# Will this change to a Trainium2 kernel pass its check?

The kernel runs 3 model parts in a row (ditl, mixerb, mamba370) on the 8 cores of one Trainium2 chip. It is written with Tile and Bass and kept as a source tree under src/, which a build step joins into one file. The check builds it, runs it in the instruction-level simulator with the race detector on, and compares the outputs with a reference. The source before the change passes.

## The change

~~~diff
--- a/src/ditl/norm2.py
+++ b/src/ditl/norm2.py
@@ -4,12 +4,16 @@
 def statistics(k, c, half, bs):
     g = lambda n: getattr(k.t, n + str(half))
     ownernorm.stats(k, c, g("nss")[:], g("nvar")[:], g("nrs")[:], k.t.blk4[:].rearrange("p q b -> p (q b)"), bs)
-def emit(k, c, half, bs, bt):
-    t, p = k.t, k.pe
+def scaled(k, c, half, bs):
+    t = k.t
     g = lambda n: getattr(t, n + str(half))
     k.dve.wait_ge(*c.rows_norm)
     ownernorm.scaled(k, c, g("x1")[:], g("nrs")[:], t.mrows[:, SCALE2, :], t.mrows[:, SHIFT2, :], g("h2c")[:], g("h2n")[:], bs)
-    p.wait_ge(k.DVE, c.dve)
+    c.h2n = c.dve
+def leave(k, c, half, bt):
+    t, p = k.t, k.pe
+    g = lambda n: getattr(t, n + str(half))
+    p.wait_ge(k.DVE, c.h2n)
     p.wait_ge(*c.bank[bt])
     for f in range(2):
         mm = p.transpose(bf16(k, bt)[:, f * 128:f * 128 + 128], g("h2n")[:, f * 128:f * 128 + 128], t.id[:])
--- a/src/schedule.py
+++ b/src/schedule.py
@@ -104,7 +104,8 @@
     mod.along_rows(k, c, mod.SCALE2, 6)
     c.rows_norm = (k.ACT, c.act)
     norm2.statistics(k, c, 1, 2)
-    norm2.emit(k, c, 1, 2, 5)
+    norm2.scaled(k, c, 1, 2)
+    norm2.leave(k, c, 1, 5)
     attention.prepare(k, c, 0)
     oproj.own_rows(k, c, 0, 5)
     oproj.prepare(k, c, 0, 5, c.pe, c.rows1)
@@ -133,10 +134,10 @@
             mfold.bias(k, c, 0, 5)
             mfold.gain(k, c, 0)
             oproj.owner(k, c, 0, 6)
+            warm.spin(k, c, 4, 0)
             norm2.statistics(k, c, 0, 2)
-            norm2.emit(k, c, 0, 2, 7)
+            norm2.scaled(k, c, 0, 2)
             finish.prepare(k, c, 0)
-            mfold.token_rows(k, c, 1, 5)
         else:
             mlp.down(k, c, 0, 0, c.hid0, (2, 3))
             mfold.bias(k, c, 1, 5)
@@ -144,7 +145,10 @@
         token_mix.emit(k, c, b, full, arrival, x_first=b == 1)
         if b == 1:
             exchange.await_credits(k, "rows")
-        warm.spin(k, c, 7, 2)
+        if b == 0:
+            norm2.leave(k, c, 0, 2)
+            mfold.token_rows(k, c, 1, 3)
+        warm.spin(k, c, 3 + 4 * b, 2)
         channel_norm.emit(k, c, b)
         warm.spin(k, c, 2, 2)
         channel_mlp.emit(k, c, b)
@@ -155,6 +159,7 @@
             mlp.down(k, c, 0, 1, c.hid0, (4, 5))
             bfold.vectors(k, c, 2)
             bfold.diagonals(k, c)
+            warm.spin(k, c, 4, 2)
         channel_mlp.owner(k, c, b, 3)
         if b == 0:
             k.pool.wait_ge(k.PE, c.pe)
~~~

## Review

The change splits norm2.emit into scaled and leave, moves leave and mfold.token_rows of the mixer's first block behind token_mix.emit and onto other banks, adds two warm.spin calls and shortens a third for block 0. What order does src/schedule.py emit around both halves, and which banks do the neighbours use?

~~~text
$ cat -n src/schedule.py | sed -n '70,149p'
70	    mod.send(k, c, t.mineA, t.mA, t.vcolA[:, dcfg.BMA:dcfg.BMA + 2], 4, at, "modA")
71	    warm.spin(k, c, 3, 7)
72	    norm1.scale(k, c, 2, g + 1, None)
73	    norm1.scale(k, c, 3, g + 2, k.act)
74	    norm1.copy_on_dve(k, c, 2)
75	    mod.columns(k, c, dcfg.L_VB, t.vrowB[:], t.vcolB[:, 0:22], 5)
76	    c.vcolB = c.dve
77	    warm.spin(k, c, 4, 7)
78	    norm1.modulate(k, c)
79	    qkv.keys_and_queries(k, c)
80	    qkv.values(k, c, (0,))
81	    attention.scores(k, c, 1)
82	    qkv.values(k, c, (1, 2, 3))
83	    attention.weigh(k, c, 1, second_modulation, qkv.copy_values)
84	    oproj.project(k, c, 1, 0, 5, (0, 1))
85	    oproj.project(k, c, 1, 1, 4, (2, 3))
86	def second_modulation(k, c):
87	    t = k.t
88	    mod.product(k, c, t.wmB, 4, dcfg.L_WMB, 0)
89	    c.mod_read = c.pe
90	    mod.columns(k, c, dcfg.L_WMB, t.vrowB2[:], t.vcolB[:, 22:26], 1)
91	    k.dve.wait_ge(k.DVE, c.dve)
92	    mod.send(k, c, t.mineB, t.mB, t.vcolB[:, dcfg.BMB:dcfg.BMB + 4], 0, c.mod_read, "modB")
93	def ditl_back(k, c):
94	    bfold.constants(k, c)
95	    oproj.own_rows(k, c, 1, 7)
96	    own = c.pe
97	    qkv.queries(k, c)
98	    mod.gathered(k, c)
99	    warm.spin(k, c, 2, 0)
100	    mod.along_rows(k, c, mod.GATE1, 1)
101	    c.rows1 = (k.ACT, c.act)
102	    oproj.prepare(k, c, 1, 7, own, c.rows1)
103	    oproj.owner(k, c, 1, 4)
104	    mod.along_rows(k, c, mod.SCALE2, 6)
105	    c.rows_norm = (k.ACT, c.act)
106	    norm2.statistics(k, c, 1, 2)
107	    norm2.emit(k, c, 1, 2, 5)
108	    attention.prepare(k, c, 0)
109	    oproj.own_rows(k, c, 0, 5)
110	    oproj.prepare(k, c, 0, 5, c.pe, c.rows1)
111	    mod.along_rows(k, c, mod.GATE2, 6)
112	    c.rows2 = (k.ACT, c.act)
113	    finish.prepare(k, c, 1)
114	    attention.transposes(k, c)
115	    warm.spin(k, c, 5, 5)
116	    mlp.up(k, c, 1, (2, 3))
117	    hid = c.hid
118	    attention.results(k, c, 0)
119	    mlp.down(k, c, 1, 0, hid, (0, 1))
120	    mlp.down(k, c, 1, 1, hid, (4, 5))
121	    mfold.columns(k, c, 6)
122	    mfold.token_rows(k, c, 0, 2)
123	    oproj.project(k, c, 0, 0, 7, (2, 3))
124	    oproj.project(k, c, 0, 1, 7, (2, 3))
125	    finish.emit(k, c, 1, 1)
126	def mixer(k, c):
127	    t = k.t
128	    x, sums, full, arrival = t.y01[:96, :], t.yss1[:96, :], t.y0f1, k.X.y01
129	    for b in mcfg.BLOCKS:
130	        token_norm.emit(k, c, b, x, sums, 3)
131	        if b == 0:
132	            finish.send(k, c, 1)
133	            mfold.bias(k, c, 0, 5)
134	            mfold.gain(k, c, 0)
135	            oproj.owner(k, c, 0, 6)
136	            norm2.statistics(k, c, 0, 2)
137	            norm2.emit(k, c, 0, 2, 7)
138	            finish.prepare(k, c, 0)
139	            mfold.token_rows(k, c, 1, 5)
140	        else:
141	            mlp.down(k, c, 0, 0, c.hid0, (2, 3))
142	            mfold.bias(k, c, 1, 5)
143	            mfold.gain(k, c, 1)
144	        token_mix.emit(k, c, b, full, arrival, x_first=b == 1)
145	        if b == 1:
146	            exchange.await_credits(k, "rows")
147	        warm.spin(k, c, 7, 2)
148	        channel_norm.emit(k, c, b)
149	        warm.spin(k, c, 2, 2)
~~~

The old order ran norm2.emit on bank 7 and mfold.token_rows on bank 5 before token_mix.emit. What stands in the remaining lines of src/schedule.py, after channel_norm.emit?

~~~text
$ cat -n src/schedule.py | sed -n '148,200p'
148	        channel_norm.emit(k, c, b)
149	        warm.spin(k, c, 2, 2)
150	        channel_mlp.emit(k, c, b)
151	        if b == 0:
152	            mlp.up(k, c, 0, (4, 5))
153	            c.hid0 = c.hid
154	        else:
155	            mlp.down(k, c, 0, 1, c.hid0, (4, 5))
156	            bfold.vectors(k, c, 2)
157	            bfold.diagonals(k, c)
158	        channel_mlp.owner(k, c, b, 3)
159	        if b == 0:
160	            k.pool.wait_ge(k.PE, c.pe)
161	            exchange.credit(k, "rows")
162	        x, sums = getattr(t, f"xn{b}")[:], getattr(t, f"xss{b}")[:]
163	        full, arrival = (t.xA, t.y1f)[b], getattr(k.X, f"xn{b}")
164	        if b == 0:
165	            channel_mlp.send(k, c, b, full)
166	    return x
167	def while_norm_travels(k, c):
168	    channel_mlp.send(k, c, 1, k.t.y1f)
169	def filler(k, c):
170	    finish.emit(k, c, 0, 5)
171	    finish.send(k, c, 0)
~~~

The earlier lines did not show src/ditl/norm2.py itself, whose function is split by the change. Which statements of emit come after the transposes, who reads h2n and the bank, and which counters does it set?

~~~text
$ cat -n src/ditl/norm2.py | sed -n '1,40p'
1	from src.common import exchange, ownernorm
2	from src.common.kit import bf16
3	from src.ditl.modulation import SCALE2, SHIFT2
4	def statistics(k, c, half, bs):
5	    g = lambda n: getattr(k.t, n + str(half))
6	    ownernorm.stats(k, c, g("nss")[:], g("nvar")[:], g("nrs")[:], k.t.blk4[:].rearrange("p q b -> p (q b)"), bs)
7	def emit(k, c, half, bs, bt):
8	    t, p = k.t, k.pe
9	    g = lambda n: getattr(t, n + str(half))
10	    k.dve.wait_ge(*c.rows_norm)
11	    ownernorm.scaled(k, c, g("x1")[:], g("nrs")[:], t.mrows[:, SCALE2, :], t.mrows[:, SHIFT2, :], g("h2c")[:], g("h2n")[:], bs)
12	    p.wait_ge(k.DVE, c.dve)
13	    p.wait_ge(*c.bank[bt])
14	    for f in range(2):
15	        mm = p.transpose(bf16(k, bt)[:, f * 128:f * 128 + 128], g("h2n")[:, f * 128:f * 128 + 128], t.id[:])
16	    mm.then_inc(k.PE, 1)
17	    c.pe += 1
18	    k.act.wait_ge(k.PE, c.pe)
19	    k.act.copy(g("h2T")[:].rearrange("p (q f) s -> p f q s", f=2), bf16(k, bt, 256).rearrange("p (f q s) -> p f q s", f=2, q=4)).then_inc(k.ACT, 1)
20	    c.act += 1
21	    c.bank[bt] = (k.ACT, c.act)
22	    k.pool.wait_ge(k.ACT, c.act)
23	    exchange.gather_slots(k, c, g("h2")[:], g("h2T")[:].rearrange("p j s -> p (j s)"), f"h2{half}")
~~~

norm2.py line 13 waits c.bank[bt] and line 21 sets it. The schedule lines name token_mix, mfold, warm, channel_norm and finish without their files' contents. Which folders of src/ are the mixer-side files in?

~~~text
$ wc -l src/*
    1 src/NAME
  206 src/build.py
   28 src/common/arena.py
   19 src/common/exchange.py
   23 src/common/kit.py
   32 src/common/ownernorm.py
   18 src/common/ownersum.py
   42 src/common/setup.py
   20 src/common/stream.py
    6 src/common/warm.py
  117 src/ditl/attention.py
   35 src/ditl/config.py
   22 src/ditl/finish.py
   42 src/ditl/mlp.py
   82 src/ditl/modulation.py
   65 src/ditl/norm1.py
   23 src/ditl/norm2.py
   57 src/ditl/oproj.py
   24 src/ditl/plan.py
   64 src/ditl/qkv.py
   32 src/main.py
   23 src/mamba370/config.py
   43 src/mamba370/conv.py
  104 src/mamba370/decay.py
   59 src/mamba370/fold.py
   15 src/mamba370/gate.py
   39 src/mamba370/link.py
   41 src/mamba370/mix.py
   70 src/mamba370/order.py
   55 src/mamba370/out.py
   18 src/mamba370/plan.py
   32 src/mamba370/rms.py
   17 src/memory.py
   68 src/mixerb/channel_mlp.py
   60 src/mixerb/channel_norm.py
   31 src/mixerb/config.py
   53 src/mixerb/fold.py
   14 src/mixerb/plan.py
   53 src/mixerb/token_mix.py
   10 src/mixerb/token_norm.py
  171 src/schedule.py
 1934 total
~~~

The listing places the mixer files in src/mixerb, with token_mix.py at 53 lines and channel_norm.py at 60, but did not show bank lines. Which banks, waits and counters does token_mix.emit use, ahead of the moved norm2.leave?

~~~text
$ cat -n src/mixerb/token_mix.py | sed -n '1,53p'
1	from src.common import exchange
2	from src.common.kit import ACT, wide
3	from src.common.stream import wait
4	from src.mixerb import config as cfg
5	UP_AT = (1, 2, 3)
6	PARTS = ((0, 512), (512, 256))
7	def emit(k, c, b, x, x_arrival, x_first):
8	    t, p, p0, a0 = k.t, k.pe, c.pe, c.act
9	    wtu, wtd = getattr(t, f"wtu{b}"), getattr(t, f"wtd{b}")
10	    tile = lambda a, i: a[:].rearrange("p (q i) c -> p i q c", i=2)[:, i]
11	    acc = lambda i, c0, n: wide(k, 4 + 2 * i, 768)[:, c0:c0 + n]
12	    def up(j):
13	        if j < 2:
14	            p.wait_ge(*c.bank[2 * j])
15	            p.wait_ge(*c.bank[2 * j + 1])
16	        else:
17	            p.wait_ge(k.ACT, a0 + 1)
18	        for i in range(2):
19	            for c0, n in PARTS:
20	                q = c0 // 256
21	                mm = p.matmul(wide(k, 2 * (j % 2), 768)[:, c0:c0 + n], lhsT=wtu[:, i, j * 128:j * 128 + 128], rhs=tile(t.hA, i)[:, q:q + n // 256, :], start=i == 0, stop=i == 1)
22	        mm.then_inc(k.PE, 1)
23	    def down(j):
24	        p.wait_ge(k.ACT, a0 + 1 + j)
25	        for i in range(2):
26	            for c0, n in PARTS:
27	                mm = p.matmul(acc(i, c0, n), lhsT=wtd[:, j, i * 128:i * 128 + 128], rhs=t.tg[:, j, c0:c0 + n], start=False, stop=j == 2)
28	            if j == 2 or i == 1:
29	                mm.then_inc(k.PE, 1)
30	    def residual():
31	        p.wait_ge(x_arrival, exchange.ARRIVED)
32	        for i in range(2):
33	            for c0, n in PARTS:
34	                q = c0 // 256
35	                p.wait_ge(*c.bank[4 + 2 * i + (c0 > 0)])
36	                p.matmul(acc(i, c0, n), lhsT=t.id[:], rhs=tile(x, i)[:, q:q + n // 256, :], start=True, stop=False)
37	    wait(k, p, cfg.l_tok(b))
38	    if x_first:
39	        residual()
40	    p.wait_ge(getattr(k.X, f"th{b}"), exchange.ARRIVED)
41	    up(0), up(1), up(2)
42	    if not x_first:
43	        residual()
44	    down(0), down(1), down(2)
45	    k.act.wait_ge(k.DVE, c.vcolM)
46	    for j in range(3):
47	        k.act.wait_ge(k.PE, p0 + UP_AT[j])
48	        col = cfg.PER_BLOCK * b + cfg.BTU + j
49	        k.act.activation(t.tg[:, j, :], wide(k, 2 * (j % 2), 768), ACT.Gelu_apprx_tanh, bias=t.vcolM[:, col:col + 1]).then_inc(k.ACT, 1)
50	    c.pe, c.act = p0 + 7, a0 + 3
51	    c.acc = p0 + 6
52	    c.bank[0] = c.bank[1] = (k.ACT, a0 + 3)
53	    c.bank[2] = c.bank[3] = (k.ACT, a0 + 2)
~~~

token_mix fills banks 0 to 3 with up() and 4 to 7 with acc(), and sets only banks 0 to 3 at lines 52 and 53. Where in a bank does warm.spin write, and does it wait for anything?

~~~text
$ cat -n src/common/warm.py | sed -n '1,6p'
1	from src.common.kit import f32
2	def spin(k, c, n, bank):
3	    k.pe.wait_ge(*c.bank[bank])
4	    k.pe.wait_ge(k.DVE, c.ident)
5	    for _ in range(n):
6	        k.pe.matmul(f32(k, bank), lhsT=k.t.id[:], rhs=k.t.ones[:].unsqueeze(1).to_broadcast([128, 4, 128]), start=True, stop=True)
~~~

spin overwrites one whole bank (line 6), waits c.bank[bank] and the ident count (lines 3 and 4), and increments nothing. What do mfold.token_rows, bias and gain read, write, wait for and count in src/mixerb/fold.py?

~~~text
$ cat -n src/mixerb/fold.py | sed -n '1,53p'
1	from src.common.kit import ALU, bf16, f32
2	from src.common.stream import wait
3	from src.mixerb import config as cfg
4	def columns(k, c, bank):
5	    t, d0 = k.t, c.dve
6	    wait(k, k.pe, cfg.L_VEC)
7	    k.pe.wait_ge(*c.bank[bank])
8	    k.pe.transpose(bf16(k, bank, 40), t.vrowM[:], t.id[:40, :40]).then_inc(k.PE, 1)
9	    k.dve.wait_ge(k.PE, c.pe + 1)
10	    k.dve.tensor_copy(t.vcolM[:], bf16(k, bank, 40)).then_inc(k.DVE, 1)
11	    k.dve.wait_ge(k.DVE, d0 + 1)
12	    for b in cfg.BLOCKS:
13	        at = cfg.PER_BLOCK * b + cfg.BC
14	        k.dve.tensor_copy(getattr(t, f"bcb{b}")[:], t.vcolM[:, at:at + 6]).then_inc(k.DVE, 1)
15	    c.pe, c.dve = c.pe + 1, d0 + 3
16	    c.vcolM = d0 + 3
17	    c.bank[bank] = (k.DVE, d0 + 1)
18	def token_rows(k, c, b, bank):
19	    t, p = k.t, k.pe
20	    wait(k, p, cfg.L_VEC)
21	    p.wait_ge(*c.bank[bank])
22	    for n in range(2):
23	        for q in range(3):
24	            mm = p.matmul(k.banks[32 * q:32 * q + 32, bank, n * 256:n * 256 + 256], lhsT=t.ones[0:1, 0:32], rhs=t.trow[:, 2 * b + n, q * 256:q * 256 + 256], start=True, stop=True)
25	    mm.then_inc(k.PE, 1)
26	    c.pe += 1
27	    k.act.wait_ge(k.PE, c.pe)
28	    k.act.copy(t.tgb[:, 2 * b:2 * b + 2, :].rearrange("p n c -> p (n c)"), f32(k, bank, 512, 96)).then_inc(k.ACT, 1)
29	    c.act = c.tgb = c.act + 1
30	    c.bank[bank] = (k.ACT, c.act)
31	def bias(k, c, b, bank):
32	    t, p, v = k.t, k.pe, k.dve
33	    w, bcb, col = getattr(t, f"wcu{b}"), getattr(t, f"bcb{b}"), cfg.PER_BLOCK * b
34	    wait(k, p, cfg.l_up(b))
35	    p.wait_ge(k.DVE, c.vcolM)
36	    p.wait_ge(*c.bank[bank])
37	    for m in range(3):
38	        for kk in range(6):
39	            mm = p.matmul(f32(k, bank)[:, m:m + 1], lhsT=w[:, kk, m * 128:m * 128 + 128], rhs=bcb[:, kk:kk + 1], start=kk == 0, stop=kk == 5)
40	    mm.then_inc(k.PE, 1)
41	    c.pe = c.raw = c.pe + 1
42	    v.wait_ge(k.PE, c.pe)
43	    v.tensor_tensor(getattr(t, f"bupf{b}")[:], f32(k, bank, 3), t.vcolM[:, col + cfg.BUP:col + cfg.BUP + 3], ALU.add).then_inc(k.DVE, 1)
44	    c.dve += 1
45	    c.bank[bank] = (k.DVE, c.dve)
46	def gain(k, c, b):
47	    t, v = k.t, k.dve
48	    w, col = getattr(t, f"wcu{b}"), cfg.PER_BLOCK * b + cfg.GC
49	    v.wait_ge(k.PE, c.raw)
50	    for kk in range(6):
51	        v.tensor_scalar(w[:, kk, :], w[:, kk, :], t.vcolM[:, col + kk:col + kk + 1], None, ALU.mult).then_inc(k.DVE, 1)
52	    c.dve += 6
53	    c.wcu[b] = c.dve
~~~

mfold.token_rows sets c.tgb and c.bank[bank] at lines 29 and 30. What does channel_norm.emit, which follows the moved code, read in the banks and on which waits?

~~~text
$ cat -n src/mixerb/channel_norm.py | sed -n '1,60p'
1	from src.common.kit import ACT, ALU, bf16, wide
2	from src.mixerb import config as cfg
3	N_AT, C_AT = (10, 15), 14
4	def emit(k, c, b):
5	    t, v, a0, d0, g0 = k.t, k.dve, c.act, c.dve, c.pool
6	    cst, cmv, cve, crs = (getattr(t, n + str(b)) for n in ("cst", "cmv", "cve", "crs"))
7	    btd = lambda i: t.vcolM[:, cfg.PER_BLOCK * b + cfg.BTD + i:cfg.PER_BLOCK * b + cfg.BTD + i + 1]
8	    acc = lambda i: wide(k, 4 + 2 * i, 768)
9	    def sums(i):
10	        v.wait_ge(k.PE, c.acc + i)
11	        for s in range(3):
12	            v.bn_stats(cst[:, i, s, :], acc(i)[:, s * 256:s * 256 + 256]).then_inc(k.DVE, 1)
13	    def joined(i, d):
14	        v.wait_ge(k.DVE, d)
15	        v.bn_aggr(cmv[:, i, :], cst[:, i].rearrange("p s f -> p (s f)")).then_inc(k.DVE, 1)
16	        v.wait_ge(k.DVE, d + 1)
17	        v.tensor_scalar(cve[:, i:i + 1], cmv[:, i, 1:2], cfg.EPS, None, ALU.add).then_inc(k.DVE, 1)
18	        v.tensor_tensor(cmv[:, i, 0:1], cmv[:, i, 0:1], btd(i), ALU.add).then_inc(k.DVE, 1)
19	        k.pool.wait_ge(k.DVE, d + 2)
20	        k.pool.tensor_tensor(crs[:, i:i + 1], cve[:, i:i + 1], t.mhalf[:, 0:1], ALU.pow).then_inc(k.POOL, 1)
21	    def normalized(i):
22	        v.wait_ge(k.POOL, g0 + 1 + i)
23	        v.wait_ge(k.ACT, a0 + 1 + i)
24	        v.wait_ge(k.DVE, d0 + (6, 13)[i])
25	        v.tensor_scalar(t.cxh[:, i, :], t.x1b[:, i, :], cmv[:, i, 0:1], crs[:, i:i + 1], ALU.subtract, ALU.mult).then_inc(k.DVE, 1)
26	    sums(0)
27	    joined(0, d0 + 3)
28	    sums(1)
29	    normalized(0)
30	    joined(1, d0 + 10)
31	    for i in range(2):
32	        k.act.wait_ge(k.DVE, d0 + (3, 9)[i])
33	        k.act.activation(t.x1b[:, i, :], acc(i), ACT.Identity, bias=btd(i)).then_inc(k.ACT, 1)
34	    transposed(k, c, 0, d0 + N_AT[0])
35	    copied(k, c, 0)
36	    normalized(1)
37	    c.act, c.dve, c.pool = a0 + 3, d0 + 15, g0 + 2
38	    c.x1b = a0 + 1
39	    c.chT = [(a0 + 3, d0 + C_AT), None]
40	    c.bank[4] = c.bank[5] = (k.ACT, a0 + 1)
41	    c.bank[6] = c.bank[7] = (k.ACT, a0 + 2)
42	def transposed(k, c, i, at):
43	    t, p = k.t, k.pe
44	    p.wait_ge(k.DVE, at)
45	    for half in range(2):
46	        p.wait_ge(*c.bank[2 * i + half])
47	        for kk in range(3):
48	            mm = p.transpose(bf16(k, 2 * i + half)[:, kk * 128:kk * 128 + 128], t.cxh[:, i, (3 * half + kk) * 128:(3 * half + kk) * 128 + 128], t.id[:])
49	    mm.then_inc(k.PE, 1)
50	    c.pe += 1
51	def copied(k, c, i):
52	    part = lambda half: (k.t.chT[:, 3 * half:3 * half + 3, i, :], bf16(k, 2 * i + half, 384).rearrange("p (k s) -> p k s", k=3))
53	    k.act.wait_ge(k.PE, c.pe)
54	    k.act.copy(*part(0)).then_inc(k.ACT, 1)
55	    k.dve.wait_ge(k.PE, c.pe)
56	    k.dve.tensor_copy(*part(1)).then_inc(k.DVE, 1)
57	def second(k, c, act, dve):
58	    transposed(k, c, 1, c.dve)
59	    copied(k, c, 1)
60	    c.chT[1] = (act, dve)
~~~

Does ownernorm record DVE's read of bank 2 in c.bank, now that leave's PE wait moved behind token_mix?

~~~text
$ cat -n src/common/ownernorm.py | sed -n '1,32p'
1	from src.common.kit import ACT, ALU, f32
2	def squares(k, c, x, sums, scratch):
3	    k.act.wait_ge(k.DVE, c.dve)
4	    k.act.activation(scratch, x, ACT.Square, accum_out=sums[:, 1:2]).then_inc(k.ACT, 1)
5	    k.pool.wait_ge(k.DVE, c.dve)
6	    k.pool.tensor_scalar(sums[:, 2:3], sums[:, 0:1], -1.0, None, ALU.mult).then_inc(k.POOL, 1)
7	    c.act, c.pool = c.act + 1, c.pool + 1
8	    c.squared = (c.act, c.pool)
9	def stats(k, c, sums, var, rs, fold, bank):
10	    n, p = sums.shape[0], k.pe
11	    ps = f32(k, bank, 3, n)
12	    p.wait_ge(*c.bank[bank])
13	    p.matmul(ps, lhsT=k.t.epsr[:, 0:n], rhs=k.t.epsr[:, 128:131], start=True, stop=False)
14	    p.wait_ge(k.ACT, c.squared[0])
15	    p.wait_ge(k.POOL, c.squared[1])
16	    p.matmul(ps, lhsT=fold, rhs=sums, start=False, stop=True).then_inc(k.PE, 1)
17	    k.dve.wait_ge(k.PE, c.pe + 1)
18	    k.dve.tensor_scalar(var, ps[:, 2:3], ps[:, 0:1], ps[:, 1:2], ALU.mult, ALU.add).then_inc(k.DVE, 1)
19	    k.dve.wait_ge(k.DVE, c.dve + 1)
20	    k.dve.tensor_scalar(var, var, 1e-6, None, ALU.max).then_inc(k.DVE, 1)
21	    k.pool.wait_ge(k.DVE, c.dve + 2)
22	    k.pool.tensor_tensor(rs, var, k.t.mhalf[:n, 0:1], ALU.pow).then_inc(k.POOL, 1)
23	    c.dve, c.pe, c.pool = c.dve + 2, c.pe + 1, c.pool + 1
24	    c.rs[bank] = c.pool
25	def scaled(k, c, x, rs, gain, shift, mid, out, bank):
26	    v, d0, n = k.dve, c.dve, x.shape[0]
27	    v.scalar_tensor_tensor(mid, x, f32(k, bank, 1, n), gain, ALU.subtract, ALU.mult).then_inc(k.DVE, 1)
28	    v.wait_ge(k.DVE, d0 + 1)
29	    v.wait_ge(k.POOL, c.rs[bank])
30	    v.scalar_tensor_tensor(out, mid, rs, shift, ALU.mult, ALU.add).then_inc(k.DVE, 1)
31	    c.dve = d0 + 2
32	    c.bank[bank] = (k.DVE, d0 + 1)
~~~

scaled records DVE's read of bank 2 at ownernorm line 32. What does finish.prepare read and wait for, now that it stands before norm2.leave?

~~~text
$ cat -n src/ditl/finish.py | sed -n '1,22p'
1	from src.common import exchange, ownersum
2	from src.common.kit import ALU, f32
3	from src.ditl.modulation import GATE2, GATE2_BIAS
4	def prepare(k, c, half):
5	    t, v = k.t, k.dve
6	    v.wait_ge(k.DVE, c.dve)
7	    v.wait_ge(*c.rows2)
8	    v.tensor_tensor(getattr(t, f"xb2{half}")[:], getattr(t, f"x1{half}")[:], t.mrows[:, GATE2_BIAS, :], ALU.add).then_inc(k.DVE, 1)
9	    c.dve = c.xb2 = c.dve + 1
10	def emit(k, c, half, bank):
11	    t, v, d0 = k.t, k.dve, c.dve
12	    g = lambda n: getattr(t, n + str(half))
13	    ownersum.emit(k, c, g("recv"), [getattr(k.X, f"rs{half}{s}") for s in "ab"], exchange.ARRIVED, 4, bank)
14	    v.wait_ge(k.PE, c.pe)
15	    v.tensor_tensor(g("x2")[:], f32(k, bank, 256), t.mrows[:, GATE2, :], ALU.mult).then_inc(k.DVE, 1)
16	    v.wait_ge(k.DVE, d0 + 1)
17	    v.scalar_tensor_tensor(g("y0")[:], g("x2")[:], 1.0, g("xb2")[:], ALU.mult, ALU.add, accum_out=g("yss")[:, 0:1]).then_inc(k.DVE, 1)
18	    c.dve = c.y0[half] = d0 + 2
19	    c.bank[bank] = (k.DVE, d0 + 1)
20	def send(k, c, half):
21	    k.pool.wait_ge(k.DVE, c.y0[half])
22	    exchange.spread_rows(k, c, getattr(k.t, f"y0f{half}")[:], getattr(k.t, f"y0{half}")[:], f"y0{half}")
~~~

What does src/ditl/mlp.py wait for in up, which reads h2 of half 0?

~~~text
$ cat -n src/ditl/mlp.py | sed -n '1,42p'
1	from src.common import exchange
2	from src.common.kit import ACT, f32
3	from src.common.stream import wait
4	from src.ditl import config as cfg
5	def up(k, c, half, banks):
6	    t, p, p0, a0 = k.t, k.pe, c.pe, c.act
7	    h2, hid = getattr(t, f"h2{half}"), getattr(t, f"hid{half}")
8	    wait(k, p, cfg.L_WUP)
9	    p.wait_ge(getattr(k.X, f"h2{half}"), exchange.ARRIVED)
10	    for m in range(4):
11	        b = banks[m % 2]
12	        p.wait_ge(*(c.bank[b] if m < 2 else (k.ACT, a0 + m - 1)))
13	        for j in range(8):
14	            mm = p.matmul(f32(k, b, 256), lhsT=t.wup[:, j, m * 128:m * 128 + 128], rhs=h2[:, :, j * 32:j * 32 + 32], start=j == 0, stop=j == 7)
15	        mm.then_inc(k.PE, 1)
16	        k.act.wait_ge(k.PE, p0 + 1 + m)
17	        k.act.activation(hid[:, m].rearrange("p i (r a) -> p r i a", a=16), f32(k, b, 256).rearrange("p (r i a) -> p r i a", r=8, i=2),
18	                         ACT.Gelu_apprx_tanh, bias=t.vcolB[:, cfg.BUP + m:cfg.BUP + m + 1]).then_inc(k.ACT, 1)
19	    c.pe, c.act = p0 + 4, a0 + 4
20	    c.hid = a0 + 1
21	    c.bank[banks[0]], c.bank[banks[1]] = (k.ACT, a0 + 3), (k.ACT, a0 + 4)
22	def down(k, c, half, i, hid, banks):
23	    t, p, p0 = k.t, k.pe, c.pe
24	    g = lambda n: getattr(t, n + str(half))
25	    wait(k, p, cfg.L_WDN)
26	    for b in banks:
27	        p.wait_ge(*c.bank[b])
28	    for m in range(4):
29	        p.wait_ge(k.ACT, hid + m)
30	        for n, b in enumerate(banks):
31	            mm = p.matmul(f32(k, b), lhsT=g("hid")[:, m, i, :], rhs=t.wdn[:, m, n * 512:n * 512 + 512], start=m == 0, stop=m == 3)
32	            if m == 3:
33	                mm.then_inc(k.PE, 1)
34	    k.act.wait_ge(k.PE, p0 + 1)
35	    k.act.copy(g("part")[:, i, 0:512], f32(k, banks[0])).then_inc(k.ACT, 1)
36	    k.dve.wait_ge(k.PE, p0 + 2)
37	    k.dve.tensor_copy(g("part")[:, i, 512:1024], f32(k, banks[1])).then_inc(k.DVE, 1)
38	    c.pe, c.act, c.dve = p0 + 2, c.act + 1, c.dve + 1
39	    c.bank[banks[0]], c.bank[banks[1]] = (k.ACT, c.act), (k.DVE, c.dve)
40	    k.pool.wait_ge(k.ACT, c.act)
41	    k.pool.wait_ge(k.DVE, c.dve)
42	    exchange.scatter_tile(k, c, g("recv")[:, i, :], g("part")[:, i, :], f"rs{half}{'ab'[i]}")
~~~

How does token_norm order its read of tgb?

~~~text
$ cat -n src/mixerb/token_norm.py | sed -n '1,10p'
1	from src.common import exchange, ownernorm
2	def emit(k, c, b, x, sums, bank):
3	    t = k.t
4	    g = lambda n: getattr(t, n + str(b))
5	    ownernorm.squares(k, c, x, sums, t.tsq[:])
6	    ownernorm.stats(k, c, sums, g("tvar")[:], g("trs")[:], t.blk3[:96].rearrange("p q b -> p (q b)"), bank)
7	    k.dve.wait_ge(k.ACT, c.tgb)
8	    ownernorm.scaled(k, c, x, g("trs")[:], t.tgb[:, 2 * b, :], t.tgb[:, 2 * b + 1, :], t.tmid[:], t.th[:], bank)
9	    k.pool.wait_ge(k.DVE, c.dve)
10	    exchange.spread_rows(k, c, t.hA[:], t.th[:], f"th{b}")
~~~

Does the changed kernel pass?

## Verdict

1. The change splits norm2.emit; for half 0 the transposes, bank copy and h20 gather, and token_rows(1), move behind token_mix(0), on banks 2 and 3. Spins are added on banks 0 and 2.
2. Moved wait: norm2.emit line 12 held PE, before token_mix, until DVE had read bank 2 and written h2n. ownernorm line 32 records the read of bank 2, and token_mix line 14 waits for it.
3. Banks 2 and 3 after token_mix: its lines 52 and 53 record the gelu reads; norm2 line 21 and mixerb fold line 30 record the new readers, and spin line 3 and channel_norm line 46 wait for them. Accumulators stay in banks 4 to 7.
4. Spins: spin line 3 waits c.bank[bank]; bank 0 waits mlp.down's reader (mlp line 39).
5. Counts: token_mix and channel_norm take c.pe and c.act where they are emitted; token_norm line 7 waits the new c.tgb.
6. Deadlock weighs most: PE waits th0 and y01 before h20 leaves. Pool emits both sends before h20, and mlp.up waits h20 later, so no cycle appears.

Forecast: passes.

## The check

~~~text
tile_stack_ditl_mixerb_mamba370.py: 39 modules, 1777 lines
Relative error of output 0 in the simulator: 2.356e-03
Relative error of output 1 in the simulator: 5.168e-03
Relative error of output 2 in the simulator: 6.840e-03
1 passed
~~~

## What the pass rests on

The check printed 1 passed, with relative errors to 6.840e-03, so the forecast held. The hold of leave on DVE's count, now kept in c.h2n, is a hand-over to look at. On which lines of lib/concourse is RaceCondition defined or described, and does it judge by order or by time?

~~~text
$ grep -rnE 'RaceCondition|race_detect|RaceDetect|vector clock|happens.before' lib/concourse
(library or docs, not printed)
~~~

Do the pages in docs describe the race detector, so that a read of h2n long after its write, but without a wait, can be judged?

~~~text
$ grep -rnE '[Rr]ace (detector|condition)|RaceCondition|happens.before' docs
(library or docs, not printed)
~~~

How does the changed src/ditl/norm2.py now stand, in particular the single line that waits for c.h2n and the one that sets it?

~~~text
$ cat -n src/ditl/norm2.py | sed -n '1,28p'
1	from src.common import exchange, ownernorm
2	from src.common.kit import bf16
3	from src.ditl.modulation import SCALE2, SHIFT2
4	def statistics(k, c, half, bs):
5	    g = lambda n: getattr(k.t, n + str(half))
6	    ownernorm.stats(k, c, g("nss")[:], g("nvar")[:], g("nrs")[:], k.t.blk4[:].rearrange("p q b -> p (q b)"), bs)
7	def scaled(k, c, half, bs):
8	    t = k.t
9	    g = lambda n: getattr(t, n + str(half))
10	    k.dve.wait_ge(*c.rows_norm)
11	    ownernorm.scaled(k, c, g("x1")[:], g("nrs")[:], t.mrows[:, SCALE2, :], t.mrows[:, SHIFT2, :], g("h2c")[:], g("h2n")[:], bs)
12	    c.h2n = c.dve
13	def leave(k, c, half, bt):
14	    t, p = k.t, k.pe
15	    g = lambda n: getattr(t, n + str(half))
16	    p.wait_ge(k.DVE, c.h2n)
17	    p.wait_ge(*c.bank[bt])
18	    for f in range(2):
19	        mm = p.transpose(bf16(k, bt)[:, f * 128:f * 128 + 128], g("h2n")[:, f * 128:f * 128 + 128], t.id[:])
20	    mm.then_inc(k.PE, 1)
21	    c.pe += 1
22	    k.act.wait_ge(k.PE, c.pe)
23	    k.act.copy(g("h2T")[:].rearrange("p (q f) s -> p f q s", f=2), bf16(k, bt, 256).rearrange("p (f q s) -> p f q s", f=2, q=4)).then_inc(k.ACT, 1)
24	    c.act += 1
25	    c.bank[bt] = (k.ACT, c.act)
26	    k.pool.wait_ge(k.ACT, c.act)
27	    exchange.gather_slots(k, c, g("h2")[:], g("h2T")[:].rearrange("p j s -> p (j s)"), f"h2{half}")
~~~

race_detector.pyi (lines 41, 75 and 112) lists RaceCondition and sender clocks, so order likely counts, not time; docs 02-psum line 206 speaks of unordered accesses to PSUM banks, and h2n is no bank; norm2.py lines 12 and 16 hold the hand-over. Does half 0 fail when its wait at line 16 asks one count less?

Line 16 of norm2.py makes PE wait for c.h2n, the count of DVE's second step in ownernorm.scaled, which writes h2n. Between the two, PE waits DVE through c.bank[2] in token_mix, for the first step alone. With one count less for half 0, the transposes read h2n0 with no order after its write. DVE has likely finished long before, since token_mix takes th0, y01 and the gelus first, so the values likely stay right and the race detector should name a RaceCondition between DVE's write and PE's read of h2n0.

~~~diff
--- a/src/ditl/norm2.py
+++ b/src/ditl/norm2.py
@@ -13,7 +13,7 @@
 def leave(k, c, half, bt):
     t, p = k.t, k.pe
     g = lambda n: getattr(t, n + str(half))
-    p.wait_ge(k.DVE, c.h2n)
+    p.wait_ge(k.DVE, c.h2n - 1 + half)
     p.wait_ge(*c.bank[bt])
     for f in range(2):
         mm = p.transpose(bf16(k, bt)[:, f * 128:f * 128 + 128], g("h2n")[:, f * 128:f * 128 + 128], t.id[:])
~~~

Likely a data race: RaceCondition on h2n0, DVE's write by scalar_tensor_tensor at ownernorm line 30 against PE's transpose at norm2 line 19. Half 1 keeps its full count.

~~~text
tile_stack_ditl_mixerb_mamba370.py: 39 modules, 1777 lines
E   concourse.bass_interp.WorkerRaceCondition: Worker process crashed during simulation: 1 (exit code 1), 2 (exit code 1), 3 (exit code 1), 4 (exit code 1), 5 (exit code 1), 6 (exit code 1), 7 (exit code 1), 8 (exit code 1)
E   Worker 1 raised bass_rust.RaceCondition: Single-core race (core 0)
E   READ(timed_kernel/h2n0_208) without proper synchronization with prior op WRITE(timed_kernel/h2n0_208) which is DVE instruction #120, but this READ is only synchronized with DVE instructions through #119.
E   Prior Instruction I-1348 : DVE TensorScalarPtr wait:S[count_pool]>=20 out=[dt.bfloat16@timed_kernel/h2n0_208_set:[[256, 128], [1, 256]]] in=[dt.float32@timed_kernel/h2c0_207_set:[[256, 128], [1, 256]], dt.float32@timed_kernel/nrs0_206_set:[[1, 128], [1, 1]], dt.float32@timed_kernel/mrows_149_set+768:[[1536, 128], [1, 256]]] op0=AluOpType.mult reverse0=False op1=AluOpType.add reverse1=False apply_transpose=False is_tensor_scalar_addr=False is_scalar_tensor_tensor=True is_tensor_tensor_scan=False negate_second_output=False  update:S[count_dve]++1 layer=timed_kernel
E   Current Instruction I-1404 :  PE Matmult wait:S[count_act]>=41 out=[dt.bfloat16@banks_set+2048:[[8192, 128], [1, 128]]] in=[dt.bfloat16@timed_kernel/id_109_set:[[128, 128], [1, 128]], dt.bfloat16@timed_kernel/h2n0_208_set:[[256, 128], [1, 128]]] start_tensor_calc=True stop_tensor_calc=True is_transpose=True tile_size=(128, 128) tile_position=(0, 0)  layer=timed_kernel
E   Prior WRITE AP: PhysicalAccessPattern(ap=[[256, 128], [1, 256]], offset=0, dtype=dt.bfloat16, dynamic_ap_info=None, memref='timed_kernel/h2n0_208', memsetref='timed_kernel/h2n0_208_set', shape_register=None, bass_ap=None)
E   Current READ AP: PhysicalAccessPattern(ap=[[256, 128], [1, 128]], offset=0, dtype=dt.bfloat16, dynamic_ap_info=None, memref='timed_kernel/h2n0_208', memsetref='timed_kernel/h2n0_208_set', shape_register=None, bass_ap=None)
E   Shadow view of prior WRITE:1077
E   Shadow view of current READ:1117
E   Prior Instruction Traceback:
E     File "test_sim_stack_ditl_mixerb_mamba370.py", line 1161, in test_tile_stack_ditl_mixerb_mamba370
E       _rtest()
E     File "test_sim_stack_ditl_mixerb_mamba370.py", line 867, in test_tile_stack_ditl_mixerb_mamba370
E       _ret = tile_stack_ditl_mixerb_mamba370_kernel(tc, ins, outs)
E     File "src/main.py:28, in tile_stack_ditl_mixerb_mamba370_kernel
E       done.update(schedule__emit(k))
E     File "src/schedule.py:34, in schedule__emit
E       x = schedule__mixer(k, c)
E     File "src/schedule.py:139, in schedule__mixer
E       ditl_norm2__scaled(k, c, 0, 2)
E     File "src/ditl/norm2.py:11, in ditl_norm2__scaled
E       common_ownernorm__scaled(k, c, g("x1")[:], g("nrs")[:], t.mrows[:, ditl_modulation__SCALE2, :], t.mrows[:, ditl_modulation__SHIFT2, :], g("h2c")[:], g("h2n")[:], bs)
E     File "src/common/ownernorm.py:30, in common_ownernorm__scaled
E       v.scalar_tensor_tensor(out, mid, rs, shift, common_kit__ALU.mult, common_kit__ALU.add).then_inc(k.DVE, 1)
E   Current Instruction Traceback:
E     File "test_sim_stack_ditl_mixerb_mamba370.py", line 1161, in test_tile_stack_ditl_mixerb_mamba370
E       _rtest()
E     File "test_sim_stack_ditl_mixerb_mamba370.py", line 867, in test_tile_stack_ditl_mixerb_mamba370
E       _ret = tile_stack_ditl_mixerb_mamba370_kernel(tc, ins, outs)
E     File "src/main.py:28, in tile_stack_ditl_mixerb_mamba370_kernel
E       done.update(schedule__emit(k))
E     File "src/schedule.py:34, in schedule__emit
E       x = schedule__mixer(k, c)
E     File "src/schedule.py:149, in schedule__mixer
E       ditl_norm2__leave(k, c, 0, 2)
E     File "src/ditl/norm2.py:19, in ditl_norm2__leave
E       mm = p.transpose(common_kit__bf16(k, bt)[:, f * 128:f * 128 + 128], g("h2n")[:, f * 128:f * 128 + 128], t.id[:])
E   caused by RuntimeError: in instruction I-1404: OpDebugInfo(OpDebugInfoData { op_name: None, tensorizer_id: None, filename: Some("tile_stack_ditl_mixerb_mamba370.py"), lineno: Some(720), bass_funcname: Some("ditl_norm2__leave"), kernel_name: Some("test_tile_stack_ditl_mixerb_mamba370:timed_kernel"), 
E   (The other workers' errors are in this exception's `raised`, and on stderr.)
1 failed
~~~

## Why

In src/ditl/norm2.py, scaled stores DVE's count in c.h2n right after the step that writes h2n. For half 0, leave is now emitted after token_mix, and at line 16 PE still waits for that count before it transposes h2n0. The changed kernel passed. With that wait one count lower for half 0, the race detector raised RaceCondition: PE's read of h2n0 was synchronized with DVE only through #119, while the write was #120. The runs do not isolate the other conditions, such as the c.bank waits on banks 2 and 3 or Pool's order of the th0, y01 and h20 sends. In these runs, PE's transposes of h2n0 held where PE waited for DVE's count of the step that writes it, and failed where it waited for one step less.

Read before the verdict: src/schedule.py:70-149, src/schedule.py:148-200, src/ditl/norm2.py:1-40, src/mixerb/token_mix.py:1-53, src/common/warm.py:1-6, src/mixerb/fold.py:1-53, src/mixerb/channel_norm.py:1-60, src/common/ownernorm.py:1-32, src/ditl/finish.py:1-22, src/ditl/mlp.py:1-42, src/mixerb/token_norm.py:1-10.
